# Will this change to a Trainium2 kernel pass its check?

The kernel runs 3 model parts in a row (nemotron, olmoe, olmo) on the 8 cores of one Trainium2 chip. It is written with Tile and Bass and kept as a source tree under src/, which a build step joins into one file. The check builds it, runs it in the instruction-level simulator with the race detector on, and compares the outputs with a reference. The source before the change passes.

## The change

~~~diff
--- a/src/nemotron/prenorm.py
+++ b/src/nemotron/prenorm.py
@@ -38,8 +38,8 @@
 def sums_low(p):
     nc, x, stat, scratch = p.nc, p.arena["n_x1"], p.arena["n_stat1"], p.arena["n_scr"]
     nc.scalar.activation(scratch[:], x[:], ACT.Copy, accum_out=stat[:, 0:1])
-    nc.gpsimd.tensor_scalar(stat[:, 60:61], stat[:, 0:1], 1.0 / c.D, None, ALU.mult)
-    nc.gpsimd.tensor_scalar(stat[:, 1:2], stat[:, 0:1], -1.0 / c.D, None, ALU.mult)
+    nc.vector.tensor_scalar(stat[:, 60:61], stat[:, 0:1], 1.0 / c.D, None, ALU.mult)
+    nc.vector.tensor_scalar(stat[:, 1:2], stat[:, 0:1], -1.0 / c.D, None, ALU.mult)
     nc.scalar.activation(scratch[:], x[:], ACT.Square, bias=stat[:, 1:2], accum_out=stat[:, 2:3])
     norms.rsqrt(p, stat[:, 61:62], stat[:, 2:3], 1.0 / c.D, c.EPS)
 def normalize_low(p):
--- a/src/schedule.py
+++ b/src/schedule.py
@@ -89,56 +89,66 @@
     n_attention.mix(p, NA, 0, (5, 6))
     n_attention.send(p, NA)
     n_qkv.rotate(p, NB, (0, 1))
-    for i in (1, 2):
-        n_attention.scores(p, i, (2, 3, 4))
-        n_attention.weights(p, i)
     n_prenorm.own_slice(p, (0, 1))
     p.gains.build(p, 7)
     n_prenorm.gains_behind(p)
-    n_out.run(p, NA, (2, 3, 7))
-    for i in (1, 2):
-        n_attention.mix(p, NB, i, (4, 5, 6))
+    n_attention.scores(p, 1, (2, 3))
+    n_attention.weights(p, 1)
+    warm.run(p, 6, 7)
+    n_out.run(p, NA, (0, 1, 7))
+    n_attention.scores(p, 2, (4, 5, 6))
+    n_attention.mix(p, NB, 1, (2, 3, 4))
+    n_attention.weights(p, 2)
+    n_attention.mix(p, NB, 2, (5, 6, 4))
     n_attention.send(p, NB)
-    e_prenorm.constants(p, (0, 1))
-    constants.run(p, 0)
-    warm.run(p, 10, 7)
+    warm.run(p, 8, 7)
     ps = n_ffn.up_fast(p, NA, 0)
     n_ffn.statistics(p, NA, 1)
     n_ffn.hidden(p, NA, ps, 0, 9, 0)
     n_out.run(p, NB, (4, 5, 6))
     p.stream.done("n_wo")
-    n_prenorm_unshift(p)
-    warm.run(p, 10, 7)
-    run_some(up := n_ffn.up_slow(p, NB, (4, 5, 6)), 1)
+    n_ffn.down_fast(p, NA, (1, 2, 3))
+    for lane in (NA, NB):
+        n_handover.unshift(p, lane)
+    e_prenorm.constants(p, (7, 0))
+    constants.run(p, 7)
+    up = n_ffn.up_slow(p, NB, (4, 5, 6))
+    run_some(up, 1)
     n_ffn.statistics(p, NB, 7)
+    run_some(up, 1)
+    n_handover.run(p, NA, 0)
     run_all(up)
     n_ffn.release(p, "up")
-    n_ffn.down_fast(p, NA, (1, 2, 3))
+def olmoe(p):
     down = n_ffn.down_slow(p, NB, (4, 5, 6))
-    run_some(down, 3)
-    n_handover.run(p, NA, 0)
-    p.filler.add(down)
-def n_prenorm_unshift(p):
-    for lane in (NA, NB):
-        n_handover.unshift(p, lane)
-def olmoe(p):
-    p.filler.run(4)
+    run_some(down, 2)
     e_prenorm.own_slice(p, EA)
     e_prenorm.run(p, EA)
     qk, v = e_qkv.multiply(p, EA, (0, 1))
     e_prenorm.statistics(p, EA, 2)
     e_qkv.send_sums(p, EA, qk, 3)
-    p.filler.finish()
-    n_ffn.release(p, "down")
-    n_ffn.send(p, NB)
     e_qkv.rotate(p, EA, v, 7)
+    run_some(down, 2)
     e_attention.norm(p, EA, 2)
     e_attention.scores(p, EA, (0,))
     e_attention.weights(p, EA)
+    run_some(down, 1)
     e_attention.mix(p, EA, (1, 3))
+    run_all(down)
+    n_ffn.release(p, "down")
+    n_ffn.send(p, NB)
+    e_out.run(p, EA, (0, 2))
+    p.filler.add(n_handover.output(p, NA, (5, 6)))
+    p.filler.run(4)
+    warm.run(p, 6, 7)
+    both = experts.up(p, EA, 0, (0, 1))
+    experts.statistics(p, EA, 2)
+    p.nc.scalar.preload_act_table(ACT.Silu)
+    experts.hidden(p, EA, 0, both)
     n_handover.run(p, NB, 4)
-    warm.run(p, 6, 7)
-    e_out.run(p, EA, (0, 2))
+    both = experts.up(p, EA, 1, (0, 1))
+    experts.hidden(p, EA, 1, both)
+    p.nc.scalar.preload_act_table_set(LN_EXP)
     e_prenorm.own_slice(p, EB)
     e_prenorm.run(p, EB)
     qk, v = e_qkv.multiply(p, EB, (4, 5))
@@ -146,33 +156,31 @@
     e_qkv.send_sums(p, EB, qk, 7)
     p.stream.done("e_wq", "e_wk", "e_wv")
     e_qkv.rotate(p, EB, v, 7)
-    both = experts.up(p, EA, 0, (0, 1))
-    experts.statistics(p, EA, 2)
-    p.nc.scalar.preload_act_table(ACT.Silu)
-    experts.hidden(p, EA, 0, both)
-    p.nc.scalar.preload_act_table_set(LN_EXP)
+    both = experts.up(p, EA, 2, (0, 1))
     e_attention.norm(p, EB, 6)
     e_attention.scores(p, EB, (4, 5))
     e_attention.weights(p, EB)
     e_attention.mix(p, EB, (6, 7, 4))
-    p.filler.add(n_handover.output(p, NA, (5, 6)))
+    p.nc.scalar.preload_act_table(ACT.Silu)
+    experts.hidden(p, EA, 2, both)
     p.filler.add(n_handover.output(p, NB, (5, 6)))
+    p.nc.scalar.preload_act_table_set(LN_EXP)
     p.filler.run(4)
     e_out.run(p, EB, (4, 7))
     p.stream.done("e_wo")
-    p.filler.run(4)
+    p.filler.finish()
+    both = experts.up(p, EB, 0, (2, 3))
+    p.stream.done("e_gate0", "e_up0")
     experts.statistics(p, EB, 4)
     p.nc.scalar.preload_act_table(ACT.Silu)
-    for e in range(4):
-        if e:
-            both = experts.up(p, EA, e, (0, 1))
-            experts.hidden(p, EA, e, both)
+    experts.hidden(p, EB, 0, both)
+    both = experts.up(p, EA, 3, (0, 1))
+    experts.hidden(p, EA, 3, both)
+    for e in range(1, 4):
         both = experts.up(p, EB, e, (2, 3))
         p.stream.done(f"e_gate{e}", f"e_up{e}")
         experts.hidden(p, EB, e, both)
-        p.filler.run(2)
-    p.nc.scalar.preload_act_table_set(LN_EXP)
-    p.filler.finish()
+    p.nc.scalar.preload_act_table_set(LN_EXP)
     experts.down_fast(p, EA, (0, 1))
     p.filler.add(experts.down_slow(p, EB, (2, 3)))
 def olmo(p):
~~~

## Review

The diff reorders src/schedule.py and moves two tensor_scalar calls in src/nemotron/prenorm.py to the vector engine. Starting from the largest hunk: what does the old schedule do around lines 60 to 139, and which stream, filler and arena calls surround the moved stages?

~~~text
$ cat -n src/schedule.py | sed -n '60,139p'
60	def run_some(units, n):
61	    for _ in range(n):
62	        next(units, None)
63	def run_all(units):
64	    for _ in units:
65	        pass
66	LN_EXP = "natural_log_exp_and_others"
67	def nemotron(p):
68	    n_prenorm.load(p)
69	    p.stream.pump()
70	    consts.build(p.nc, p.arena)
71	    n_prenorm.load_late(p)
72	    p.gains.load(p)
73	    e_prenorm.load(p)
74	    constants.load(p)
75	    warm.run(p, 30, 7)
76	    n_prenorm.normalize_top(p)
77	    n_prenorm.sums_low(p)
78	    n_prenorm.normalize_low(p)
79	    n_prenorm.gains(p, 3)
80	    n_prenorm.turn(p, (4, 5, 6))
81	    n_prenorm.tables(p, 7)
82	    qk, v = n_qkv.multiply(p, (0, 1, 2))
83	    n_qkv.release(p)
84	    n_qkv.evacuate(p, NA, qk, v)
85	    n_qkv.rotate(p, NA, (3,))
86	    n_attention.scores(p, 0, (4,))
87	    n_qkv.evacuate(p, NB, qk, v)
88	    n_attention.weights(p, 0)
89	    n_attention.mix(p, NA, 0, (5, 6))
90	    n_attention.send(p, NA)
91	    n_qkv.rotate(p, NB, (0, 1))
92	    for i in (1, 2):
93	        n_attention.scores(p, i, (2, 3, 4))
94	        n_attention.weights(p, i)
95	    n_prenorm.own_slice(p, (0, 1))
96	    p.gains.build(p, 7)
97	    n_prenorm.gains_behind(p)
98	    n_out.run(p, NA, (2, 3, 7))
99	    for i in (1, 2):
100	        n_attention.mix(p, NB, i, (4, 5, 6))
101	    n_attention.send(p, NB)
102	    e_prenorm.constants(p, (0, 1))
103	    constants.run(p, 0)
104	    warm.run(p, 10, 7)
105	    ps = n_ffn.up_fast(p, NA, 0)
106	    n_ffn.statistics(p, NA, 1)
107	    n_ffn.hidden(p, NA, ps, 0, 9, 0)
108	    n_out.run(p, NB, (4, 5, 6))
109	    p.stream.done("n_wo")
110	    n_prenorm_unshift(p)
111	    warm.run(p, 10, 7)
112	    run_some(up := n_ffn.up_slow(p, NB, (4, 5, 6)), 1)
113	    n_ffn.statistics(p, NB, 7)
114	    run_all(up)
115	    n_ffn.release(p, "up")
116	    n_ffn.down_fast(p, NA, (1, 2, 3))
117	    down = n_ffn.down_slow(p, NB, (4, 5, 6))
118	    run_some(down, 3)
119	    n_handover.run(p, NA, 0)
120	    p.filler.add(down)
121	def n_prenorm_unshift(p):
122	    for lane in (NA, NB):
123	        n_handover.unshift(p, lane)
124	def olmoe(p):
125	    p.filler.run(4)
126	    e_prenorm.own_slice(p, EA)
127	    e_prenorm.run(p, EA)
128	    qk, v = e_qkv.multiply(p, EA, (0, 1))
129	    e_prenorm.statistics(p, EA, 2)
130	    e_qkv.send_sums(p, EA, qk, 3)
131	    p.filler.finish()
132	    n_ffn.release(p, "down")
133	    n_ffn.send(p, NB)
134	    e_qkv.rotate(p, EA, v, 7)
135	    e_attention.norm(p, EA, 2)
136	    e_attention.scores(p, EA, (0,))
137	    e_attention.weights(p, EA)
138	    e_attention.mix(p, EA, (1, 3))
139	    n_handover.run(p, NB, 4)
~~~

The old lines 68 to 139 show the stage order, p.stream, p.filler and the bank tuples. Hazards to close: tiles that share bytes after the reorder, PSUM banks, stream release order, filler order. Where are arena, stream and filler made, and which stages place or release memory through them?

~~~text
$ grep -rnE 'arena\.(place|free|drop|alias|release|open|close|[a-z_]+)\(|class |stream\.[a-z_]+\(|filler|def (place|plan|release|layout|regions)' src
src/nemotron/ffn.py:19:    ps = p.arena.psum(bank, (P, c.FT, lane.wide), F32, "up")
src/nemotron/ffn.py:29:        ps = p.arena.psum(banks[turn % len(banks)], (P, 3, lane.n), F32, "up")
src/nemotron/ffn.py:71:def release(p, what):
src/nemotron/ffn.py:73:    p.stream.done(*names)
src/nemotron/qkv.py:33:def release(p):
src/nemotron/qkv.py:34:    p.stream.done(*(f"n_w{n}{k}" for k in range(PARTS) for n in "qkv"))
src/schedule.py:4:from src.common.filler import Filler
src/schedule.py:69:    p.stream.pump()
src/schedule.py:109:    p.stream.done("n_wo")
src/schedule.py:120:    p.filler.add(down)
src/schedule.py:125:    p.filler.run(4)
src/schedule.py:131:    p.filler.finish()
src/schedule.py:147:    p.stream.done("e_wq", "e_wk", "e_wv")
src/schedule.py:158:    p.filler.add(n_handover.output(p, NA, (5, 6)))
src/schedule.py:159:    p.filler.add(n_handover.output(p, NB, (5, 6)))
src/schedule.py:160:    p.filler.run(4)
src/schedule.py:162:    p.stream.done("e_wo")
src/schedule.py:163:    p.filler.run(4)
src/schedule.py:171:        p.stream.done(f"e_gate{e}", f"e_up{e}")
src/schedule.py:173:        p.filler.run(2)
src/schedule.py:175:    p.filler.finish()
src/schedule.py:177:    p.filler.add(experts.down_slow(p, EB, (2, 3)))
src/schedule.py:179:    p.filler.run(2)
src/schedule.py:181:    p.filler.finish()
src/schedule.py:182:    p.stream.done(*(f"e_down{e}" for e in range(4)))
src/schedule.py:184:    p.filler.add(cache.turn_keys(p, (5, 6)))
src/schedule.py:185:    p.filler.run(10)
src/schedule.py:187:    p.filler.finish()
src/common/warm.py:3:    ps = p.arena.psum(bank, (P, 4, P), F32, "warm")
src/common/filler.py:2:class Filler:
src/common/arena.py:5:class Buf:
src/common/arena.py:33:class Arena:
src/common/gains.py:3:class Gains:
src/common/gains.py:11:    def plan(self, first, built, last):
src/common/stream.py:8:class Weights:
src/common/stream.py:17:class Item:
src/common/stream.py:28:class Bytes:
src/common/stream.py:49:class Stream:
src/common/stream.py:75:                tiles.append(self.arena.raw((P, n, item.row), BF16, at, f"{item.name}_{a}"))
src/common/lanes.py:3:class Lane:
(58 lines in all)
~~~

The grep led to src/common/arena.py as the maker of buffers and PSUM tiles, and it named src/common/stream.py and src/common/filler.py for the rest. How does the class Buf from line 5 decide where a tile lies and how long it lives, and does arena check overlaps?

~~~text
$ cat -n src/common/arena.py | sed -n '1,80p'
1	from dataclasses import dataclass
2	from src.common.types import BANK, BYTES
3	USABLE = 207 * 1024
4	@dataclass(frozen=True)
5	class Buf:
6	    name: str
7	    shape: tuple
8	    dtype: object
9	    first: str
10	    last: str
11	    @property
12	    def nbytes(self):
13	        n = BYTES[self.dtype]
14	        for d in self.shape[1:]:
15	            n *= d
16	        return -(-n // 32) * 32
17	def solve(bufs, stages):
18	    at = {s: i for i, s in enumerate(stages)}
19	    placed, offsets = [], {}
20	    for b in sorted(bufs, key=lambda b: -b.nbytes):
21	        lo, hi = at[b.first], at[b.last]
22	        assert lo <= hi, b
23	        rivals = sorted((o, n) for o, n, l, h in placed if l <= hi and lo <= h)
24	        pos = 0
25	        for o, n in rivals:
26	            if pos + b.nbytes <= o:
27	                break
28	            pos = max(pos, o + n)
29	        placed.append((pos, b.nbytes, lo, hi))
30	        assert b.name not in offsets, b.name
31	        offsets[b.name] = pos
32	    return offsets, max(o + n for o, n, _, _ in placed)
33	class Arena:
34	    def __init__(self, tc, stack, bufs, stages):
35	        self.bufs = {b.name: b for b in bufs}
36	        self.offsets, self.top = solve(bufs, stages)
37	        self.pool = stack.enter_context(tc.sbuf_pool(name="arena", bufs=1))
38	        self.banks = stack.enter_context(tc.psum_pool(name="banks", bufs=1))
39	        self.tiles, self.count = {}, 0
40	    def __getitem__(self, name):
41	        if name not in self.tiles:
42	            b = self.bufs[name]
43	            self.tiles[name] = self.pool.tile(list(b.shape), b.dtype, name=name, offset=self.offsets[name])
44	        return self.tiles[name]
45	    def raw(self, shape, dtype, offset, name):
46	        return self.pool.tile(list(shape), dtype, name=name, offset=offset)
47	    def psum(self, bank, shape, dtype, name="ps"):
48	        assert 0 <= bank and bank * BANK < 8 * BANK
49	        self.count += 1
50	        return self.banks.tile(list(shape), dtype, name=f"{name}_{self.count}", offset=bank * BANK)
~~~

The function solve at lines 17 to 32 packs buffers by the stages named in Buf.first and Buf.last, and __getitem__ makes a tile once at its fixed offset, so a reordered schedule can break declared lifetimes. Where are the Buf entries and the stage list, and which names do they give to the moved stages?

~~~text
$ grep -rnE 'Buf\(|buf\(|STAGES|^def plan|stages|"(n|e)_[a-z_]+", *"(n|e)_' src
src/nemotron/plan.py:4:STAGES = ["n_norm", "n_qkv", "n_attn", "n_out", "n_up", "n_down", "n_hand"]
src/nemotron/plan.py:6:norm, qkv, attn, out, up, down, hand = STAGES
src/nemotron/plan.py:8:    Buf("n_x0", (c.TOP, c.D), BF16, norm, norm),
src/nemotron/plan.py:9:    Buf("n_x1", (c.T - c.TOP, c.D), BF16, norm, norm),
src/nemotron/plan.py:10:    Buf("n_scr", (c.T - c.TOP, c.D), BF16, norm, norm),
src/nemotron/plan.py:11:    Buf("n_stat0", (c.TOP, 64), F32, norm, attn),
src/nemotron/plan.py:12:    Buf("n_stat1", (c.T - c.TOP, 64), F32, norm, attn),
src/nemotron/plan.py:13:    Buf("n_gbrow", (24, 256), BF16, norm, norm),
src/nemotron/plan.py:14:    Buf("n_gb", (P, 2, c.CH), F32, norm, norm),
src/nemotron/plan.py:15:    Buf("n_own0", (c.TOP, c.COLS), BF16, norm, attn),
src/nemotron/plan.py:16:    Buf("n_own1", (c.T - c.TOP, c.COLS), BF16, norm, attn),
src/nemotron/plan.py:17:    Buf("n_meanb", (P, c.T), F32, norm, LATE),
src/nemotron/plan.py:18:    Buf("n_xc", (P, c.TILES, c.T), F32, norm, up),
src/nemotron/plan.py:19:    Buf("n_h", (P, c.CH, c.T), BF16, norm, qkv),
src/nemotron/plan.py:20:    Buf("n_rope", (P, 2, 2, 2, c.ROPE_HALF), BF16, norm, qkv),
src/nemotron/plan.py:21:    Buf("n_cos", (64, c.T), BF16, norm, attn),
src/nemotron/plan.py:22:    Buf("n_sin", (64, c.T), BF16, norm, attn),
src/nemotron/plan.py:23:    Buf("n_qk", (P, c.HEADS + 1, c.T), BF16, qkv, attn),
src/nemotron/plan.py:24:    Buf("n_turn", (64, c.HEADS + 1, c.T), F32, qkv, attn),
src/nemotron/plan.py:25:    Buf("n_gw", (P, c.FT, 2), F32, up, hand),
src/nemotron/plan.py:29:        Buf(f"n_v{i}", (n, c.HD), BF16, qkv, out),
src/nemotron/plan.py:30:        Buf(f"n_s{i}", (n, c.HEADS, at + n), F32, attn, out),
src/nemotron/plan.py:31:        Buf(f"n_p{i}", (n, c.HEADS, at + n), BF16, attn, out),
src/nemotron/plan.py:32:        Buf(f"n_sm{i}", (n, 32), F32, attn, out),
src/nemotron/plan.py:34:    BUFS += [Buf(f"n_pT{i}{k}", (m, c.HEADS, n), BF16, attn, out) for k, (_, m) in enumerate(c.BLOCKS[: i + 1])]
src/nemotron/plan.py:38:        Buf(lane("n_mix"), (P, c.HEADS * n), BF16, attn, out),
src/nemotron/plan.py:39:        Buf(lane("n_mixall"), (P, 8, c.HEADS * n), BF16, attn, up),
src/nemotron/plan.py:40:        Buf(lane("n_u"), (P, c.TILES, n), F32, out, end),
src/nemotron/plan.py:41:        Buf(lane("n_sq"), (P, c.TILES, n), F32, out, up),
src/nemotron/plan.py:42:        Buf(lane("n_ug"), (P, c.TILES * lane.wide), BF16, norm, up),
src/nemotron/plan.py:43:        Buf(lane("n_ugall"), (P, 8, c.TILES * lane.wide), BF16, out, down),
src/nemotron/plan.py:44:        Buf(lane("n_st"), (1, 2 * n), F32, out, down),
src/nemotron/plan.py:45:        Buf(lane("n_stall"), (8, 2 * n), F32, out, down),
src/nemotron/plan.py:46:        Buf(lane("n_mr"), (P, 4, n), F32, up, down),
src/nemotron/plan.py:47:        Buf(lane("n_t0"), (P, 9 if lane is c.A else 3, n), F32, up, down),
src/nemotron/plan.py:48:        Buf(lane("n_t1"), (P, 9 if lane is c.A else 3, n), F32, up, down),
src/nemotron/plan.py:49:        Buf(lane("n_hid"), (P, c.FT, n), BF16, up, end),
src/nemotron/plan.py:50:        Buf(lane("n_part"), (P, 8, c.TILES * n), BF16, down, end),
src/nemotron/plan.py:51:        Buf(lane("n_recv"), (P, 8, c.TILES * n), BF16, down, end),
src/nemotron/plan.py:52:        Buf(lane("n_y"), (P, c.TILES * n), BF16, hand, end),
(117 lines in all)
~~~

The grep showed the nemotron lifetimes, where some NA or NB tiles end at a variable called end, and n_meanb ends at LATE. For the moved down_slow and handover of NB: what are end and LATE, on lines 1 to 60 of src/nemotron/plan.py?

~~~text
$ cat -n src/nemotron/plan.py | sed -n '1,60p'
1	from src.common.arena import Buf
2	from src.common.types import BF16, F32, P
3	from src.nemotron import config as c
4	STAGES = ["n_norm", "n_qkv", "n_attn", "n_out", "n_up", "n_down", "n_hand"]
5	LATE = "e_attn"
6	norm, qkv, attn, out, up, down, hand = STAGES
7	BUFS = [
8	    Buf("n_x0", (c.TOP, c.D), BF16, norm, norm),
9	    Buf("n_x1", (c.T - c.TOP, c.D), BF16, norm, norm),
10	    Buf("n_scr", (c.T - c.TOP, c.D), BF16, norm, norm),
11	    Buf("n_stat0", (c.TOP, 64), F32, norm, attn),
12	    Buf("n_stat1", (c.T - c.TOP, 64), F32, norm, attn),
13	    Buf("n_gbrow", (24, 256), BF16, norm, norm),
14	    Buf("n_gb", (P, 2, c.CH), F32, norm, norm),
15	    Buf("n_own0", (c.TOP, c.COLS), BF16, norm, attn),
16	    Buf("n_own1", (c.T - c.TOP, c.COLS), BF16, norm, attn),
17	    Buf("n_meanb", (P, c.T), F32, norm, LATE),
18	    Buf("n_xc", (P, c.TILES, c.T), F32, norm, up),
19	    Buf("n_h", (P, c.CH, c.T), BF16, norm, qkv),
20	    Buf("n_rope", (P, 2, 2, 2, c.ROPE_HALF), BF16, norm, qkv),
21	    Buf("n_cos", (64, c.T), BF16, norm, attn),
22	    Buf("n_sin", (64, c.T), BF16, norm, attn),
23	    Buf("n_qk", (P, c.HEADS + 1, c.T), BF16, qkv, attn),
24	    Buf("n_turn", (64, c.HEADS + 1, c.T), F32, qkv, attn),
25	    Buf("n_gw", (P, c.FT, 2), F32, up, hand),
26	]
27	for i, (at, n) in enumerate(c.BLOCKS):
28	    BUFS += [
29	        Buf(f"n_v{i}", (n, c.HD), BF16, qkv, out),
30	        Buf(f"n_s{i}", (n, c.HEADS, at + n), F32, attn, out),
31	        Buf(f"n_p{i}", (n, c.HEADS, at + n), BF16, attn, out),
32	        Buf(f"n_sm{i}", (n, 32), F32, attn, out),
33	    ]
34	    BUFS += [Buf(f"n_pT{i}{k}", (m, c.HEADS, n), BF16, attn, out) for k, (_, m) in enumerate(c.BLOCKS[: i + 1])]
35	for lane in (c.A, c.B):
36	    n, end = lane.n, hand if lane is c.A else LATE
37	    BUFS += [
38	        Buf(lane("n_mix"), (P, c.HEADS * n), BF16, attn, out),
39	        Buf(lane("n_mixall"), (P, 8, c.HEADS * n), BF16, attn, up),
40	        Buf(lane("n_u"), (P, c.TILES, n), F32, out, end),
41	        Buf(lane("n_sq"), (P, c.TILES, n), F32, out, up),
42	        Buf(lane("n_ug"), (P, c.TILES * lane.wide), BF16, norm, up),
43	        Buf(lane("n_ugall"), (P, 8, c.TILES * lane.wide), BF16, out, down),
44	        Buf(lane("n_st"), (1, 2 * n), F32, out, down),
45	        Buf(lane("n_stall"), (8, 2 * n), F32, out, down),
46	        Buf(lane("n_mr"), (P, 4, n), F32, up, down),
47	        Buf(lane("n_t0"), (P, 9 if lane is c.A else 3, n), F32, up, down),
48	        Buf(lane("n_t1"), (P, 9 if lane is c.A else 3, n), F32, up, down),
49	        Buf(lane("n_hid"), (P, c.FT, n), BF16, up, end),
50	        Buf(lane("n_part"), (P, 8, c.TILES * n), BF16, down, end),
51	        Buf(lane("n_recv"), (P, 8, c.TILES * n), BF16, down, end),
52	        Buf(lane("n_y"), (P, c.TILES * n), BF16, hand, end),
53	    ]
54	PARTS = 6
55	STEP = c.CH // PARTS
56	UP_STEP = 3
57	def attention_loads(p):
58	    s, ins = p.stream, p.ins
59	    for k in range(PARTS):
60	        for n, cols in (("q", c.COLS), ("k", c.HD), ("v", c.HD)):
~~~

The lifetimes of n_mr, n_t0, n_t1, n_stall and n_ugall end at down, the stage before hand, while the diff moves NB work behind olmoe prenorm. Which olmoe buffers are placed from which stage, according to the Buf entries and stage names of src/olmoe?

~~~text
$ grep -rnE . src/olmoe/plan.py
1:from src.common.arena import Buf
2:from src.common.types import BF16, F32, P
3:from src.olmoe import config as c
4:STAGES = ["e_norm", "e_qkv", "e_attn", "e_out", "e_up", "e_down", "e_hand"]
5:norm, qkv, attn, out, up, down, hand = STAGES
6:LATE = "o_attn"
7:def lane_bufs(lane):
8:    n = lane.n
9:    if lane is c.A:
10:        begin = late = {s: s for s in STAGES}
11:        end = hand
12:    else:
13:        begin = {norm: out, qkv: out, attn: out}
14:        late = {norm: up, qkv: up, attn: up, out: up, up: down, down: LATE, hand: LATE}
15:        end = LATE
16:    table = [
17:        ("e_xg", (P, c.CH, n), BF16, norm, qkv),
18:        ("e_sq", (P, c.CH, n), BF16, norm, qkv),
19:        ("e_rstdb", (P, n), F32, norm, qkv),
20:        ("e_rstdt", (n, 1), F32, norm, qkv),
21:        ("e_raw4", (P, 4, n), F32, qkv, qkv),
22:        ("e_sq4", (P, 4, n), F32, qkv, qkv),
23:        ("e_st", (1, 2 * n), F32, qkv, attn),
24:        ("e_stall", (8, 2 * n), F32, qkv, attn),
25:        ("e_rqk", (P, 2, n), F32, attn, attn),
26:        ("e_qg", (P, 4, n), BF16, qkv, attn),
27:        ("e_qr", (P, 4, n), F32, qkv, attn),
28:        ("e_qt", (P, 4, n), F32, qkv, attn),
29:        ("e_s", (n, c.HEADS, lane.at + n), F32, attn, attn),
30:        ("e_p", (n, c.HEADS, lane.at + n), BF16, attn, attn),
31:        ("e_sm", (n, 32), F32, attn, attn),
32:        ("e_mix", (P, c.HEADS * n), BF16, attn, out),
33:        ("e_mixall", (P, 8, c.HEADS * n), BF16, attn, out),
34:        ("e_x", (P, c.TILES, n), F32, norm, end),
35:        ("e_sq2", (P, c.TILES, n), F32, out, out),
36:        ("e_ug", (P, c.TILES * n), BF16, out, up),
37:        ("e_ugall", (P, 8, c.TILES * n), BF16, out, up),
38:        ("e_st2", (1, n), F32, out, up),
39:        ("e_st2all", (8, n), F32, out, up),
40:        ("e_r2", (P, 1 + c.EXPERTS, n), F32, up, up),
(77 lines in all)
~~~

LATE is e_attn, so n_u, n_recv, n_part, n_hid, n_y of NB and n_meanb are placed only to e_attn, and e_sq2, e_ug, e_ugall of lane A begin at e_out, where the diff now runs before the NB handover. What sizes do the shapes have, from the constants in src?

~~~text
$ grep -rnE '^[A-Z][A-Z_]*(, *[A-Z_]+)* *= |Lane\(|BUFS|P = |solve\(|Arena\(' src
src/nemotron/config.py:2:T = 192
src/nemotron/config.py:3:TOP = 128
src/nemotron/config.py:4:D = 3072
src/nemotron/config.py:5:CH = D // 128
src/nemotron/config.py:6:HEADS = 3
src/nemotron/config.py:7:HD = 128
src/nemotron/config.py:8:COLS = D // 8
src/nemotron/config.py:9:TILES = COLS // 128
src/nemotron/config.py:10:FF = 9216 // 8
src/nemotron/config.py:11:FT = FF // 128
src/nemotron/config.py:12:EPS = "eps5"
src/nemotron/config.py:13:SCALE = 0.088388348
src/nemotron/config.py:14:ROPE_HALF = 32
src/nemotron/config.py:15:ALL = ("core_a", "core_b", "hbm")
src/nemotron/config.py:16:SPEC = {
src/nemotron/config.py:26:GAINS = [("nemotron_g_m", COLS), ("nemotron_b_m", COLS)]
src/nemotron/config.py:27:A = Lane("A", 0, 48, ((0, 48),), None, extra=2)
src/nemotron/config.py:28:B = Lane("B", 48, 144, ((48, 80), (128, 64)), "b")
src/nemotron/config.py:29:BLOCKS = A.blocks + B.blocks
src/nemotron/plan.py:4:STAGES = ["n_norm", "n_qkv", "n_attn", "n_out", "n_up", "n_down", "n_hand"]
src/nemotron/plan.py:5:LATE = "e_attn"
src/nemotron/plan.py:7:BUFS = [
src/nemotron/plan.py:28:    BUFS += [
src/nemotron/plan.py:34:    BUFS += [Buf(f"n_pT{i}{k}", (m, c.HEADS, n), BF16, attn, out) for k, (_, m) in enumerate(c.BLOCKS[: i + 1])]
src/nemotron/plan.py:37:    BUFS += [
src/nemotron/plan.py:54:PARTS = 6
src/nemotron/plan.py:55:STEP = c.CH // PARTS
src/nemotron/plan.py:56:UP_STEP = 3
src/nemotron/prenorm.py:4:LOW = c.T - c.TOP
src/nemotron/prenorm.py:5:HALVES = ((0, 0, c.TOP), (1, c.TOP, LOW))
src/nemotron/prenorm.py:6:PER = 5
src/schedule.py:36:STAGES = n_plan.STAGES + e_plan.STAGES + o_plan.STAGES
src/schedule.py:37:SHARED = [
src/schedule.py:66:LN_EXP = "natural_log_exp_and_others"
src/schedule.py:204:    bufs = consts.plan(first, last) + gains.plan(first, "n_out", last) + n_plan.BUFS + e_plan.bufs("n_norm") + o_plan.bufs("n_norm") + SHARED
src/schedule.py:205:    arena = Arena(tc, stack, bufs, STAGES)
src/common/arena.py:3:USABLE = 207 * 1024
src/common/arena.py:17:def solve(bufs, stages):
src/common/arena.py:36:        self.offsets, self.top = solve(bufs, stages)
src/common/stream.py:5:PAD = 16
(101 lines in all)
~~~

The constants put the nemotron lanes at 48 and 144 columns, with D 3072, 3 heads, 3 tiles and 9 FF tiles; olmoe sizes are still unread. The result of two live tiles that share bytes depends on the library: where does it say what a tile at a given offset waits for?

~~~text
$ grep -rnE 'overlap|offset=|released? (when|after|once|by)|last (use|access|read)|slot.*(wait|release)|deadlock' docs
(library or docs, not printed)
~~~

The grep pointed to docs/trainium-docs/programming-models/02-tile.md lines 48 to 65: tiles placed by hand may overlap, and a first write then waits for tiles written earlier. What happens when the older tile is used after the first write of the newer one?

~~~text
$ cat -n docs/trainium-docs/programming-models/02-tile.md | sed -n '44,72p'
(library or docs, not printed)
~~~

Line 48 of 02-tile.md says that, for tiles placed with offset=, the first write of a tile waits for the last use of the tiles that were written before it on the same bytes. Which tiles does the NB handover read and write, and on which engines?

~~~text
$ grep -rnE . src/nemotron/handover.py
1:from src.common import exchange
2:from src.common.types import ACT, ALU, BF16, F32, P
3:from src.nemotron import config as c
4:def run(p, lane, bank):
5:    nc, a, n = p.nc, p.arena, lane.n
6:    ps = a.psum(bank, (P, c.TILES, n), F32, "ysum")
7:    for r in range(8):
8:        nc.tensor.matmul(ps[:].rearrange("p i t -> p (i t)"), a["ident"][:], a[lane("n_recv")][:, r], start=r == 0, stop=r == 7)
9:    u, y = a[lane("n_u")], a[lane("n_y")]
10:    nc.vector.tensor_tensor(y[:].rearrange("p (i t) -> p i t", i=c.TILES), ps[:], u[:], ALU.add)
11:    exchange.gather(p.tc, (a[lane("x1")][:], y[:], exchange.SLOTS), stream=lane.stream)
12:def unshift(p, lane):
13:    mean = p.arena["n_meanb"][:, lane.cols].unsqueeze(1).to_broadcast((P, c.TILES, lane.n))
14:    p.nc.vector.tensor_tensor(p.arena[lane("n_u")][:], p.arena[lane("n_u")][:], mean, ALU.add)
15:def output(p, lane, banks):
16:    nc, a = p.nc, p.arena
17:    y = a[lane("x1")][:].rearrange("p r (i t) -> p (r i) t", i=c.TILES)
18:    half, turn = c.D // 2, 0
19:    for at, n in lane.blocks:
20:        for k in range(2):
21:            out = a[f"n_out{turn % 2}"][:n]
22:            turn += 1
23:            for q in range(2):
24:                ps = a.psum(banks[q % len(banks)], (n, 6, P), BF16, "out")
25:                for i in range(6):
26:                    nc.tensor.transpose(ps[:, i], y[:, 12 * k + 6 * q + i, at - lane.at : at - lane.at + n], a["ident"][:])
27:                nc.scalar.activation(out[:, 768 * q : 768 * (q + 1)], ps[:].rearrange("p i t -> p (i t)"), ACT.Copy)
28:                if q == 0:
29:                    yield
30:            nc.scalar.dma_start(out=p.outs[0][at : at + n, half * k : half * (k + 1)], in_=out)
31:            yield
~~~

handover.py line 8 reads n_recv on the tensor engine, line 10 reads n_u and writes n_y on the vector engine. Lane A tiles that start at e_out come first in the changed order. What are the olmoe lane sizes, and where are e_sq2, e_ug, e_ugall and e_st2 written and read?

~~~text
$ grep -rnE 'Lane\(|^(T|D|CH|COLS|HEADS|TILES|EXPERTS|FF|FT) =|e_sq2|e_ug|e_st2|"e_hid|"e_r2|"e_x"|"e_g[a-z0-9]*", \(|"e_[a-z0-9]+", \(' src/olmoe
src/olmoe/experts.py:7:    nc.tensor.matmul(ps[:], a["ones32"][:8, :], a[lane("e_st2all")][:], start=True, stop=True)
src/olmoe/experts.py:8:    r = a[lane("e_r2")]
src/olmoe/experts.py:13:    x = a[lane("e_ugall")][:].rearrange("p r (i t) -> p (r i) t", i=c.TILES)
src/olmoe/experts.py:23:    t, r = a[lane(f"e_t{e % 2}")], a[lane("e_r2")]
src/olmoe/experts.py:27:    nc.vector.tensor_tensor(a[lane("e_hid")][:, c.FT * e : c.FT * (e + 1)], t[:, 0], t[:, 1], ALU.mult)
src/olmoe/experts.py:35:        hid = a[lane("e_hid")][:, c.FT * e + k]
src/olmoe/experts.py:50:            matmul.chain(nc, ps[:, i], ((w[f"e_down{e}"](k, at), a[lane("e_hid")][:, c.FT * e + k]) for e, k in pairs))
src/olmoe/handover.py:9:    nc.vector.tensor_tensor(a[lane("e_y")][:], ps[:], a[lane("e_x")][:].rearrange("p i t -> p (i t)"), ALU.add)
src/olmoe/config.py:2:T = 128
src/olmoe/config.py:3:D = 2048
src/olmoe/config.py:4:CH = D // 128
src/olmoe/config.py:5:HEADS = 2
src/olmoe/config.py:6:COLS = D // 8
src/olmoe/config.py:7:TILES = COLS // 128
src/olmoe/config.py:8:EXPERTS = 4
src/olmoe/config.py:9:FF = 512
src/olmoe/config.py:10:FT = FF // 128
src/olmoe/config.py:29:A = Lane("A", 0, 48, ((0, 48),), None)
src/olmoe/config.py:30:B = Lane("B", 48, 80, ((48, 80),), "b")
src/olmoe/plan.py:17:        ("e_xg", (P, c.CH, n), BF16, norm, qkv),
src/olmoe/plan.py:18:        ("e_sq", (P, c.CH, n), BF16, norm, qkv),
src/olmoe/plan.py:19:        ("e_rstdb", (P, n), F32, norm, qkv),
src/olmoe/plan.py:20:        ("e_rstdt", (n, 1), F32, norm, qkv),
src/olmoe/plan.py:21:        ("e_raw4", (P, 4, n), F32, qkv, qkv),
src/olmoe/plan.py:22:        ("e_sq4", (P, 4, n), F32, qkv, qkv),
src/olmoe/plan.py:23:        ("e_st", (1, 2 * n), F32, qkv, attn),
src/olmoe/plan.py:24:        ("e_stall", (8, 2 * n), F32, qkv, attn),
src/olmoe/plan.py:25:        ("e_rqk", (P, 2, n), F32, attn, attn),
src/olmoe/plan.py:26:        ("e_qg", (P, 4, n), BF16, qkv, attn),
src/olmoe/plan.py:27:        ("e_qr", (P, 4, n), F32, qkv, attn),
src/olmoe/plan.py:28:        ("e_qt", (P, 4, n), F32, qkv, attn),
src/olmoe/plan.py:29:        ("e_s", (n, c.HEADS, lane.at + n), F32, attn, attn),
src/olmoe/plan.py:30:        ("e_p", (n, c.HEADS, lane.at + n), BF16, attn, attn),
src/olmoe/plan.py:31:        ("e_sm", (n, 32), F32, attn, attn),
src/olmoe/plan.py:32:        ("e_mix", (P, c.HEADS * n), BF16, attn, out),
src/olmoe/plan.py:33:        ("e_mixall", (P, 8, c.HEADS * n), BF16, attn, out),
src/olmoe/plan.py:34:        ("e_x", (P, c.TILES, n), F32, norm, end),
src/olmoe/plan.py:35:        ("e_sq2", (P, c.TILES, n), F32, out, out),
src/olmoe/plan.py:36:        ("e_ug", (P, c.TILES * n), BF16, out, up),
src/olmoe/plan.py:37:        ("e_ugall", (P, 8, c.TILES * n), BF16, out, up),
(63 lines in all)
~~~

olmoe lane A has n 48 and 2 tiles; experts.up, whose line 13 in experts.py takes e_ugall of lane A, reads it before the moved NB handover. The grep did not show who writes e_ug, e_sq2, e_ugall and e_st2. What does the olmoe out module write and read, and in what order?

~~~text
$ grep -rnE . src/olmoe/out.py
grep: src/olmoe/out.py: No such file or directory
~~~

The file src/olmoe/out.py does not exist, so the writers of e_ug, e_ugall, e_sq2 and e_st2 stay unread. What was read leaves the byte overlap of n_recv, n_u or n_y of lane NB with lane A tiles from e_out as the heaviest open risk. Does the check stop on a cycle of waits?

## Verdict

1. The change moves NB's n_handover.run from before e_out.run(EA) (old schedule lines 139 to 141) to after experts.up and experts.hidden of EA, expert 0.
2. Before: nemotron/plan.py lines 5, 36, 40 and 49 to 52 end n_u, n_hid, n_part, n_recv, n_y of NB at e_attn; n_meanb ends there too. olmoe/plan.py lines 35 to 37 start e_sq2, e_ug, e_ugall of lane A at e_out. arena.py lines 23 to 28 let such tiles share bytes. The schedule kept the declared order.
3. Now: the lane A tiles are used first, yet handover.py line 8 reads n_recv on the tensor engine and line 10 reads n_u and writes n_y on the vector engine. The plan is unchanged.
4. 02-tile.md line 48: with offset=, the first write of a tile waits for the last use of each tile that was written before it on shared bytes. experts.py line 13 takes e_ugall before the handover. If e_ugall shares bytes with n_recv, its write waits for a later tensor read, while tensor work ahead of that read waits for e_ugall: likely a cycle. The exact offsets were not worked out, so the overlap is likely, not proven.
5. Open: n_handover.run(NA) now precedes the end of up_slow(NB), while n_y A starts at n_hand and n_ugall, n_t0, n_t1 of NB end at n_down; whether an overlap there gives a cycle was not worked out.
6. Open with less weight: PSUM banks, stream release order, filler order, and the prenorm move to the vector engine. Their deciding lines were not read.

Forecast: deadlock.

## The check

~~~text
tile_stack_nemotron_olmoe_olmo.py: 42 modules, 1595 lines
E   concourse.bass_interp.DeadlockException: Deadlock detected!
E   Tile e_gate3_0_3085 (needed by I-6879, InstRemoteWaitInc from src/common/stream.py:83) is waiting for a slot of tag 'offset=80000 bytes=4096 bufs=1 align_bytes=32' of pool 'arena' (bufs=1); live tiles on the bytes of that tag's free slots: e_wq_0_779.
E   Tile e_ugallA_2581 (needed by I-2582, InstRemoteDMABroadcastHostgenTriggerAnt from src/common/exchange.py:7) is waiting for a slot of tag 'offset=18944 bytes=1536 bufs=1 align_bytes=32' of pool 'arena' (bufs=1); live tiles on the bytes of that tag's free slots: n_recvB_2531.
E   Tile e_st2A_2578 (needed by I-2579, InstTensorCopy from src/olmoe/out_proj.py:18) is waiting for a slot of tag 'offset=20480 bytes=192 bufs=1 align_bytes=32' of pool 'arena' (bufs=1); live tiles on the bytes of that tag's free slots: n_recvB_2531.
E   If tiles on the same bytes must be live at the same time, give one of them other bytes, for example with offset= or a larger ring window.
Core 0 deadlocked waiting for tile slot e_gate3_0_3085 (space=SB, bytes=524288, tag=Some("offset=80000 bytes=4096 bufs=1 align_bytes=32_arena_95")) in I-6879
Core 0 deadlocked waiting for tile slot e_ugallA_2581 (space=SB, bytes=196608, tag=Some("offset=18944 bytes=1536 bufs=1 align_bytes=32_arena_95")) in I-2582
Core 0 deadlocked waiting for tile slot e_st2A_2578 (space=SB, bytes=24576, tag=Some("offset=20480 bytes=192 bufs=1 align_bytes=32_arena_95")) in I-2579
(cores stuck: [0]; every core's waits and its program are in check.log)
1 failed
~~~

## Finding the cause

The output names n_recvB as the live tile under e_ugallA and e_st2A, and e_wq_0 under e_gate3_0; the first pair matches the moved NB handover. What stands in the changed schedule between e_out of EA and the NB handover?

~~~text
$ cat -n src/schedule.py | sed -n '104,183p'
104	    warm.run(p, 8, 7)
105	    ps = n_ffn.up_fast(p, NA, 0)
106	    n_ffn.statistics(p, NA, 1)
107	    n_ffn.hidden(p, NA, ps, 0, 9, 0)
108	    n_out.run(p, NB, (4, 5, 6))
109	    p.stream.done("n_wo")
110	    n_ffn.down_fast(p, NA, (1, 2, 3))
111	    for lane in (NA, NB):
112	        n_handover.unshift(p, lane)
113	    e_prenorm.constants(p, (7, 0))
114	    constants.run(p, 7)
115	    up = n_ffn.up_slow(p, NB, (4, 5, 6))
116	    run_some(up, 1)
117	    n_ffn.statistics(p, NB, 7)
118	    run_some(up, 1)
119	    n_handover.run(p, NA, 0)
120	    run_all(up)
121	    n_ffn.release(p, "up")
122	def olmoe(p):
123	    down = n_ffn.down_slow(p, NB, (4, 5, 6))
124	    run_some(down, 2)
125	    e_prenorm.own_slice(p, EA)
126	    e_prenorm.run(p, EA)
127	    qk, v = e_qkv.multiply(p, EA, (0, 1))
128	    e_prenorm.statistics(p, EA, 2)
129	    e_qkv.send_sums(p, EA, qk, 3)
130	    e_qkv.rotate(p, EA, v, 7)
131	    run_some(down, 2)
132	    e_attention.norm(p, EA, 2)
133	    e_attention.scores(p, EA, (0,))
134	    e_attention.weights(p, EA)
135	    run_some(down, 1)
136	    e_attention.mix(p, EA, (1, 3))
137	    run_all(down)
138	    n_ffn.release(p, "down")
139	    n_ffn.send(p, NB)
140	    e_out.run(p, EA, (0, 2))
141	    p.filler.add(n_handover.output(p, NA, (5, 6)))
142	    p.filler.run(4)
143	    warm.run(p, 6, 7)
144	    both = experts.up(p, EA, 0, (0, 1))
145	    experts.statistics(p, EA, 2)
146	    p.nc.scalar.preload_act_table(ACT.Silu)
147	    experts.hidden(p, EA, 0, both)
148	    n_handover.run(p, NB, 4)
149	    both = experts.up(p, EA, 1, (0, 1))
150	    experts.hidden(p, EA, 1, both)
151	    p.nc.scalar.preload_act_table_set(LN_EXP)
152	    e_prenorm.own_slice(p, EB)
153	    e_prenorm.run(p, EB)
154	    qk, v = e_qkv.multiply(p, EB, (4, 5))
155	    e_prenorm.statistics(p, EB, 6)
156	    e_qkv.send_sums(p, EB, qk, 7)
157	    p.stream.done("e_wq", "e_wk", "e_wv")
158	    e_qkv.rotate(p, EB, v, 7)
159	    both = experts.up(p, EA, 2, (0, 1))
160	    e_attention.norm(p, EB, 6)
161	    e_attention.scores(p, EB, (4, 5))
162	    e_attention.weights(p, EB)
163	    e_attention.mix(p, EB, (6, 7, 4))
164	    p.nc.scalar.preload_act_table(ACT.Silu)
165	    experts.hidden(p, EA, 2, both)
166	    p.filler.add(n_handover.output(p, NB, (5, 6)))
167	    p.nc.scalar.preload_act_table_set(LN_EXP)
168	    p.filler.run(4)
169	    e_out.run(p, EB, (4, 7))
170	    p.stream.done("e_wo")
171	    p.filler.finish()
172	    both = experts.up(p, EB, 0, (2, 3))
173	    p.stream.done("e_gate0", "e_up0")
174	    experts.statistics(p, EB, 4)
175	    p.nc.scalar.preload_act_table(ACT.Silu)
176	    experts.hidden(p, EB, 0, both)
177	    both = experts.up(p, EA, 3, (0, 1))
178	    experts.hidden(p, EA, 3, both)
179	    for e in range(1, 4):
180	        both = experts.up(p, EB, e, (2, 3))
181	        p.stream.done(f"e_gate{e}", f"e_up{e}")
182	        experts.hidden(p, EB, e, both)
183	    p.nc.scalar.preload_act_table_set(LN_EXP)
~~~

The same output also names src/common/stream.py line 83 with e_gate3_0 waiting for e_wq_0. How does the stream place and issue weight tiles, and can its wait stand by itself or only follow from the blocked tile slots?

~~~text
$ cat -n src/common/stream.py | sed -n '26,105p'
26	    def nbytes(self):
27	        return -(-self.chunks * self.row * BYTES[BF16] // 64) * 64
28	class Bytes:
29	    def __init__(self, size):
30	        self.free, self.clock = [(0, size, 0)], 0
31	    def take(self, n):
32	        best = None
33	        for i, (lo, _, _) in enumerate(self.free):
34	            end, since = lo, 0
35	            for a, b, t in self.free[i:]:
36	                if a != end or end >= lo + n:
37	                    break
38	                end, since = b, max(since, t)
39	            if end >= lo + n and (best is None or since < best[0]):
40	                best = (since, lo)
41	        if best is None:
42	            return None
43	        lo, hi = best[1], best[1] + n
44	        self.free = sorted(x for a, b, t in self.free for x in ((a, min(b, lo), t), (max(a, hi), b, t)) if x[0] < x[1])
45	        return lo
46	    def give(self, lo, hi):
47	        self.clock += 1
48	        self.free = sorted([*self.free, (lo, hi, self.clock)])
49	class Stream:
50	    def __init__(self, tc, arena):
51	        self.tc, self.nc, self.arena = tc, tc.nc, arena
52	        self.base = -(-arena.top // 64) * 64
53	        self.bytes = Bytes(USABLE - self.base)
54	        self.waiting, self.live, self.tiles = deque(), {}, {}
55	        self.ring = deque(tc.alloc_semaphore(f"stream{i}") for i in range(RING))
56	    def load(self, name, src, shape, run=None):
57	        run = run or shape[2]
58	        runs = shape[2] // run
59	        assert runs * run == shape[2]
60	        row = shape[2] if runs == 1 else runs * (run + PAD)
61	        step = min(shape[1], max(1, PIECE // (shape[2] * BYTES[BF16] * P))) if src is not None else shape[1]
62	        self.waiting.append(Item(name, src, shape[1], row, run, runs, step))
63	    def pump(self):
64	        while self.waiting:
65	            item = self.waiting[0]
66	            lo = self.bytes.take(item.nbytes)
67	            if lo is None:
68	                return
69	            self.waiting.popleft()
70	            self.live[item.name] = (lo, lo + item.nbytes)
71	            tiles = []
72	            for a in range(0, item.chunks, item.step):
73	                n = min(item.step, item.chunks - a)
74	                at = self.base + lo + a * item.row * BYTES[BF16]
75	                tiles.append(self.arena.raw((P, n, item.row), BF16, at, f"{item.name}_{a}"))
76	                if item.src is not None:
77	                    self._start(item, tiles[-1], item.src[:, a : a + n])
78	            self.tiles[item.name] = Weights(tiles, item.step, item.run)
79	    def _start(self, item, t, src):
80	        sem = self.ring[0]
81	        self.ring.rotate(-1)
82	        n = src.shape[1] if item.runs > 1 else 1
83	        with self.tc.tile_critical(name="load", done={(sem, 16 * n): [t]}):
84	            if item.runs == 1:
85	                self.nc.sync.dma_start(out=t[:], in_=src).then_inc(sem, 16)
86	                return
87	            for j in range(n):
88	                dst, one = (x[:, j].rearrange("p (r n) -> p r n", r=item.runs)[:, :, : item.run] for x in (t, src))
89	                self.nc.sync.dma_start(out=dst, in_=one).then_inc(sem, 16)
90	    def done(self, *names):
91	        for name in names:
92	            self.bytes.give(*self.live.pop(name))
93	        self.pump()
94	    def __getitem__(self, name):
95	        assert name in self.live, f"{name} is not loaded"
96	        return self.tiles[name]
~~~

The offsets of e_ugallA and e_st2A in the message come from the buffers gathered at line 204 of the old schedule.py; that of e_gate3_0 comes from stream.py line 74. Does the code after line 184 bound the arena top against the stream window, so that a longer lifetime can be judged for room?

~~~text
$ cat -n src/schedule.py | sed -n '184,250p'
184	    experts.down_fast(p, EA, (0, 1))
185	    p.filler.add(experts.down_slow(p, EB, (2, 3)))
186	def olmo(p):
187	    p.filler.run(2)
188	    e_handover.run(p, EA, 4)
189	    p.filler.finish()
190	    p.stream.done(*(f"e_down{e}" for e in range(4)))
191	    experts.send(p, EB)
192	    p.filler.add(cache.turn_keys(p, (5, 6)))
193	    p.filler.run(10)
194	    o_qkv.run(p)
195	    p.filler.finish()
196	    o_attention.scores(p)
197	    o_attention.softmax(p)
198	    e_handover.run(p, EB, 5)
199	    o_attention.mix(p)
200	    run_all(e_handover.output(p, EA, (4, 5)))
201	    run_all(e_handover.output(p, EB, (4, 5)))
202	    o_out.run(p)
203	    p.nc.scalar.preload_act_table(ACT.Silu)
204	    o_ffn.up(p)
205	    p.nc.scalar.preload_act_table_set(LN_EXP)
206	    o_ffn.down(p, (6, 7))
207	    finish.run(p, (0, 1))
208	def run(tc, stack, ins, outs):
209	    nc = tc.nc
210	    first, last = STAGES[0], STAGES[-1]
211	    gains = Gains(n_config.GAINS + e_config.GAINS + o_config.GAINS)
212	    bufs = consts.plan(first, last) + gains.plan(first, "n_out", last) + n_plan.BUFS + e_plan.bufs("n_norm") + o_plan.bufs("n_norm") + SHARED
213	    arena = Arena(tc, stack, bufs, STAGES)
214	    p = Program(tc, nc, ins, outs, arena, Stream(tc, arena), Filler(), gains)
215	    print("arena", arena.top)
216	    pid = nc.gpsimd.partition_id()
217	    p.cols = lambda n: bass.ds(pid * n, n)
218	    nc.scalar.preload_act_table_set(LN_EXP)
219	    loads(p)
220	    with tc.manual_schedule():
221	        nemotron(p)
222	        olmoe(p)
223	        olmo(p)
~~~

The schedule shows n_handover.run of NB at line 148, after e_out.run of EA at 140 and hidden at 147; Stream.base at stream.py line 52 follows the arena top. What does check.log say of the arena top and of the blocked and live tiles?

~~~text
$ grep -rnE '^ *arena|waiting for a slot|recvB|AssertionError|[Ww]aiting for|waits for|e_wq_0' check.log
3:Core 0, ins I-2583, InstRegisterAlu from src/common/exchange.py:7 deadlocked waiting for instruction I-2582, InstRemoteDMABroadcastHostgenTriggerAnt from src/common/exchange.py:7 to start in instruction I-2583
4:Core 0, ins I-2584, InstRemoteDMABroadcastHostgenTriggerAnt from src/common/exchange.py:10 deadlocked waiting for instruction I-2582, InstRemoteDMABroadcastHostgenTriggerAnt from src/common/exchange.py:7 to complete in instruction I-2584
5:Core 0, ins I-2584, InstRemoteDMABroadcastHostgenTriggerAnt from src/common/exchange.py:10 deadlocked waiting for instruction I-2583, InstRegisterAlu from src/common/exchange.py:7 to start in instruction I-2584
6:Core 0, ins I-2585, InstRemoteDMABroadcastHostgenTriggerAnt from src/common/exchange.py:10 deadlocked waiting for instruction I-2582, InstRemoteDMABroadcastHostgenTriggerAnt from src/common/exchange.py:7 to complete in instruction I-2585
7:Core 0, ins I-2585, InstRemoteDMABroadcastHostgenTriggerAnt from src/common/exchange.py:10 deadlocked waiting for instruction I-2579, InstTensorCopy from src/olmoe/out_proj.py:18 to complete in instruction I-2585
8:Core 0, ins I-2585, InstRemoteDMABroadcastHostgenTriggerAnt from src/common/exchange.py:10 deadlocked waiting for instruction I-2584, InstRemoteDMABroadcastHostgenTriggerAnt from src/common/exchange.py:10 to start in instruction I-2585
9:Core 0, ins I-2586, InstRemoteWaitInc from src/common/exchange.py:12 deadlocked waiting for instruction I-2584, InstRemoteDMABroadcastHostgenTriggerAnt from src/common/exchange.py:10 to complete in instruction I-2586
10:Core 0, ins I-2586, InstRemoteWaitInc from src/common/exchange.py:12 deadlocked waiting for instruction I-2585, InstRemoteDMABroadcastHostgenTriggerAnt from src/common/exchange.py:10 to start in instruction I-2586
11:Core 0, ins I-2586, InstRemoteWaitInc from src/common/exchange.py:12 deadlocked waiting for instruction I-2582, InstRemoteDMABroadcastHostgenTriggerAnt from src/common/exchange.py:7 to start in instruction I-2586
12:Core 0, ins I-2587, InstRemoteWaitInc from src/common/exchange.py:12 deadlocked waiting for instruction I-2585, InstRemoteDMABroadcastHostgenTriggerAnt from src/common/exchange.py:10 to complete in instruction I-2587
13:Core 0, ins I-2587, InstRemoteWaitInc from src/common/exchange.py:12 deadlocked waiting for instruction I-2586, InstRemoteWaitInc from src/common/exchange.py:12 to start in instruction I-2587
14:Core 0, ins I-2587, InstRemoteWaitInc from src/common/exchange.py:12 deadlocked waiting for instruction I-2582, InstRemoteDMABroadcastHostgenTriggerAnt from src/common/exchange.py:7 to start in instruction I-2587
15:Core 0, ins I-2632, InstMatmult from src/common/matmul.py:5 deadlocked waiting for instruction I-2586, InstRemoteWaitInc from src/common/exchange.py:12 to complete in instruction I-2632
[cut]
~~~

The change also adds handover output of NA to the filler at schedule line 141. From which stage to which do the SHARED entries of schedule.py live?

~~~text
$ cat -n src/schedule.py | sed -n '34,62p'
34	from src.olmoe import prenorm as e_prenorm
35	from src.olmoe import qkv as e_qkv
36	STAGES = n_plan.STAGES + e_plan.STAGES + o_plan.STAGES
37	SHARED = [
38	    Buf("x1A", (P, 8, 3 * NA.n), BF16, "n_hand", "e_up"),
39	    Buf("x1B", (P, 8, 3 * NB.n), BF16, "n_hand", "e_up"),
40	    Buf("n_out0", (P, 1536), BF16, "n_hand", "e_up"),
41	    Buf("n_out1", (P, 1536), BF16, "n_hand", "e_up"),
42	    Buf("x2A", (P, 8, 2 * EA.n), BF16, "e_hand", "o_out"),
43	    Buf("x2B", (P, 8, 2 * EB.n), BF16, "e_hand", "o_out"),
44	]
45	def loads(p):
46	    n_plan.attention_loads(p)
47	    n_plan.ffn_loads(p)
48	    e_plan.attention_loads(p)
49	    for e in range(4):
50	        e_plan.up_loads(p, e)
51	    for e in range(4):
52	        e_plan.down_loads(p, e)
53	    o_plan.turned_keys(p)
54	    for g in range(cache.GROUPS):
55	        o_plan.cache_load(p, "k", g)
56	    o_plan.qkv_loads(p)
57	    for g in range(cache.GROUPS):
58	        o_plan.cache_load(p, "v", g)
59	    o_plan.rest_loads(p)
60	def run_some(units, n):
61	    for _ in range(n):
62	        next(units, None)
~~~

By plan.py line 13, lane B tiles of olmoe that the table starts at e_norm, e_qkv or e_attn start at e_out, and NB lifetimes lengthened to e_out would meet them. Which entries close the table and how do begin and late apply to lane B, from line 38 on?

~~~text
$ cat -n src/olmoe/plan.py | sed -n '38,77p'
38	        ("e_st2", (1, n), F32, out, up),
39	        ("e_st2all", (8, n), F32, out, up),
40	        ("e_r2", (P, 1 + c.EXPERTS, n), F32, up, up),
41	        ("e_t0", (P, 2, c.FT, n), F32, up, up),
42	        ("e_t1", (P, 2, c.FT, n), F32, up, up),
43	        ("e_hid", (P, c.EXPERTS * c.FT, n), BF16, up, down),
44	        ("e_part", (P, 8, c.TILES * n), BF16, down, end),
45	        ("e_recv", (P, 8, c.TILES * n), BF16, down, end),
46	        ("e_y", (P, c.TILES * n), BF16, hand, end),
47	    ]
48	    bufs = [Buf(lane(name), shape, dtype, begin.get(first, first), late.get(last, last)) for name, shape, dtype, first, last in table]
49	    for k, m in enumerate([48] if lane is c.A else [48, 80]):
50	        bufs.append(Buf(lane(f"e_pT{k}"), (m, c.HEADS, n), BF16, begin.get(attn, attn), late[attn]))
51	    return bufs
52	def bufs(begin):
53	    return [
54	        Buf("e_rope", (P, 2, 1, 2, c.HALF), BF16, begin, norm),
55	        Buf("e_cos", (P, c.T), BF16, begin, up),
56	        Buf("e_sin", (P, c.T), BF16, begin, up),
57	        Buf("e_gates", (P, c.EXPERTS), BF16, begin, norm),
58	        Buf("e_gateb", (P, c.EXPERTS, c.T), F32, begin, down),
59	        Buf("e_qk", (P, 4, c.T), BF16, attn, up),
60	        Buf("e_vA", (c.A.n, c.COLS), BF16, qkv, up),
61	        Buf("e_vB", (c.B.n, c.COLS), BF16, out, up),
62	        Buf("e_out0", (80, c.D), BF16, hand, LATE),
63	        Buf("e_out1", (80, c.D), BF16, hand, LATE),
64	        *lane_bufs(c.A),
65	        *lane_bufs(c.B),
66	    ]
67	def attention_loads(p):
68	    for n in "qkvo":
69	        w = p.ins[f"olmoe_w_{n}"][:, :].rearrange("(j p) n -> p j n", p=P)
70	        p.stream.load(f"e_w{n}", w, (P, c.CH, c.COLS))
71	def up_loads(p, e):
72	    for n in ("gate", "up"):
73	        w = p.ins[f"olmoe_w_{n}"][e].rearrange("(j p) f -> p j f", p=P)
74	        p.stream.load(f"e_{n}{e}", w, (P, c.CH, c.FF))
75	def down_loads(p, e):
76	    w = p.ins["olmoe_w_down"][e].rearrange("(k p) n -> p k n", p=P)
77	    p.stream.load(f"e_down{e}", w, (P, c.FT, c.D), run=512)
~~~

check.log line 2 gives arena top 63616; its first lines on blocked instructions name the exchange of e_out. The olmoe plan starts many lane B tiles at e_out, so a stage of its own before e_out would keep the longer NB lifetimes apart from them. Does the check pass with such a stage before e_out?

The build reports e_ugallA (offset 18944, 1536 bytes) and e_st2A (offset 20480) waiting for n_recvB. The change moved n_handover.run of NB to src/schedule.py line 148, after e_out.run of EA at line 140 and experts.up at line 144. Its matmul in src/nemotron/handover.py line 8 is the last use of n_recvB. src/nemotron/plan.py line 5 still ends n_recvB at e_attn, and src/olmoe/plan.py lines 37 and 38 start e_ugallA and e_st2A at e_out, so solve in arena.py could give them shared bytes, and the message shows that it did. The tensor matmuls I-2632 onward wait for the gather into e_ugallA, the gather waits for n_recvB, and the handover matmul likely stands behind them on the tensor engine. The wait of e_gate3_0 for e_wq_0 likely only follows from this.

~~~diff
--- a/src/nemotron/plan.py
+++ b/src/nemotron/plan.py
@@ -2,7 +2,7 @@
 from src.common.types import BF16, F32, P
 from src.nemotron import config as c
 STAGES = ["n_norm", "n_qkv", "n_attn", "n_out", "n_up", "n_down", "n_hand"]
-LATE = "e_attn"
+LATE = "e_lead"
 norm, qkv, attn, out, up, down, hand = STAGES
 BUFS = [
     Buf("n_x0", (c.TOP, c.D), BF16, norm, norm),
--- a/src/olmoe/plan.py
+++ b/src/olmoe/plan.py
@@ -1,13 +1,14 @@
 from src.common.arena import Buf
 from src.common.types import BF16, F32, P
 from src.olmoe import config as c
-STAGES = ["e_norm", "e_qkv", "e_attn", "e_out", "e_up", "e_down", "e_hand"]
-norm, qkv, attn, out, up, down, hand = STAGES
+STAGES = ["e_norm", "e_qkv", "e_attn", "e_lead", "e_out", "e_up", "e_down", "e_hand"]
+norm, qkv, attn, lead, out, up, down, hand = STAGES
 LATE = "o_attn"
 def lane_bufs(lane):
     n = lane.n
     if lane is c.A:
-        begin = late = {s: s for s in STAGES}
+        late = {s: s for s in STAGES}
+        begin = {**late, out: lead, up: lead}
         end = hand
     else:
         begin = {norm: out, qkv: out, attn: out}
~~~

The build likely gets past the exchange of e_out, since the NB tiles of nemotron and the lane A tiles of olmoe are now rivals in Arena.solve at e_lead. The arena top likely stays near 63616 because lane B tiles of olmoe still start at e_out, and the check likely passes.

~~~text
tile_stack_nemotron_olmoe_olmo.py: 42 modules, 1596 lines
Relative error of output 0 in the simulator: 5.198e-03
Relative error of output 1 in the simulator: 5.937e-03
Relative error of output 2 in the simulator: 7.798e-03
1 passed
~~~

The fix was run again with one part left out at a time (lines of the changed kernel):
- src/nemotron/plan.py:5: needed; without it: E   concourse.bass_interp.DeadlockException: Deadlock detected!
- src/olmoe/plan.py:4: needed; without it: E   NameError: name 'lead' is not defined
- src/olmoe/plan.py:10: needed; without it: E   concourse.bass_interp.DeadlockException: Deadlock detected!

## Why

The change moves n_handover.run of NB, which reads n_recvB on the tensor engine, behind e_out.run and experts.up of EA. Under the plans e_ugallA and e_st2A share bytes with n_recvB, and the build stopped with both waiting for it. Matmul I-2632 waited for the exchange of e_ugallA; the handover matmul likely stood behind such matmuls, closing the cycle. With NB's late lifetimes and lane A's starts meeting at e_lead, the check passed; with either edit left out, it deadlocked. The runs do not isolate which other NB tiles needed this.

In these runs, the build failed where e_ugallA and e_st2A were written ahead of the last read of n_recvB on shared bytes; the check held where that read came first, or where their declared lifetimes met in a stage.

Read before the verdict: src/schedule.py:60-139, src/common/arena.py:1-80, src/nemotron/plan.py:1-60, docs/trainium-docs/programming-models/02-tile.md:44-72.
